# Will this change to a Trainium2 kernel pass its check?

The kernel runs 3 model parts in a row (tinystar, lstm, stablelm) on the 8 cores of one Trainium2 chip. It is written with Tile and Bass and kept as a source tree under src/, which a build step joins into one file. The check builds it, runs it in the instruction-level simulator with the race detector on, and compares the outputs with a reference. The source before the change passes.

## The change

~~~diff
--- a/src/duet.py
+++ b/src/duet.py
@@ -32,7 +32,7 @@
             s.done(s.pe, self.c.ident)
         return piece
     def by_step(self, n):
-        return lambda s: s.give(("inputs", n // 2), s.dve, cell.by_step(s, s.dve, self.ls, n // 2, n % 2))
+        return lambda s: s.give(("inputs", n // 2, n % 2), s.dve, cell.by_step(s, s.dve, self.ls, n // 2, n % 2))
     def own_inputs(self, i):
         def piece(s):
             s.sp.wait(s.dve, s.dve.n)
@@ -65,14 +65,14 @@
     def spread(self, g):
         return lambda s: self.decode.spread(s, g)
     def pieces(self):
-        low, high = (0, 1), (2, 3)
+        one = lambda n: self.drive(n // 2, range(4), (n % 2,))
         return (
-            (self.second_drive, self.by_step(2), self.by_step(3), self.own_inputs(0), self.turn(2), self.late(3), self.drive(1, low), self.turn(2)),
-            (self.drive(1, high), self.by_step(4), self.by_step(5), self.own_inputs(1), self.columns, self.late(3), self.drive(2, low)),
-            (self.product(0), self.drive(2, (2,)), self.first_rows, self.by_step(6), self.by_step(7), self.turn(2), self.late(3),
-             self.drive(2, (3,)), self.turned_rows(0), self.turn(3), self.warm(4)),
-            (self.drive(3, (0, 1, 2)), self.turn(1), self.statistics, self.late(3), self.own_inputs(2)),
-            (self.drive(3, (3,)), self.turn(3), self.late(3), self.own_inputs(3), self.own_columns, self.qkv(0), self.turn(1), self.warm(2)),
+            (self.second_drive, self.by_step(2), self.by_step(3), self.own_inputs(0), self.turn(2), self.late(3), one(2), self.turn(2)),
+            (one(3), self.by_step(4), self.turn(1), self.columns, self.late(3), self.own_inputs(1), one(4)),
+            (self.product(0), self.drive(2, (0, 1), (1,)), self.first_rows, self.by_step(5), self.turn(2), self.late(3), self.drive(2, (2, 3), (1,)),
+             self.turned_rows(0), self.turn(2), self.warm(4)),
+            (self.statistics, self.by_step(6), self.late(3), self.own_inputs(2), one(6)),
+            (self.by_step(7), self.turn(3), self.late(3), self.own_inputs(3), self.own_columns, self.qkv(0), one(7), self.turn(2)),
             (self.turn(4), self.late(4), self.qkv(1), self.turn(1), self.rotate, self.turn(1), self.warm(4)),
             (self.product(1), self.queries, self.decode.prepare, self.late(4), self.turn(4), self.scores(0), self.turned_rows(1), self.rows(0)),
             (self.late(4), self.product(2), self.exp, self.turn(4), self.scores(1), self.weigh(0), self.scores(2), self.rows(1), self.weigh(1),
@@ -83,7 +83,7 @@
         inputs = lambda n: lambda: start.send_inputs(ls, self.exchange, n)
         rows = lambda i: lambda: self.outputs.rows(self.exchange, ls, i)
         tokens = lambda: self.outputs.tokens(self.exchange, ls)
-        return ((inputs(4), inputs(5)), (inputs(6), inputs(7)), (lambda: gather(sl.x[:], ls.first[:]),), (), (rows(0),), (), (rows(1),),
+        return ((inputs(4),), (inputs(5), inputs(6)), (lambda: gather(sl.x[:], ls.first[:]), inputs(7)), (), (rows(0),), (), (rows(1),),
                 (rows(2), tokens))
     def run(self, outputs):
         self.outputs = outputs
@@ -98,16 +98,15 @@
             self.stream.pump(s, 2)
             self.keys.turn(s, 4)
         for n, (pieces, sends) in enumerate(zip(self.pieces(), self.sends())):
-            steps.run(lanes, arena, c, ls, n, self.exchange, pieces, sends)
+            steps.run(lanes, arena, c, ls, n, self.exchange, pieces, sends, n < 2)
             if n == 3:
                 norm.power(lanes, c, sl, self.exchange.cc.last_trigger)
                 with Section(lanes, "centre") as s:
                     heads.turned(s, arena, c, sl)
         self.mix()
+        outputs.rows(self.exchange, ls, 3)
         for half in range(2):
             self.exchange.gather(sl.mixall[half][:].rearrange("p r u b -> p r (u b)"), sl.mixt[half][:].rearrange("p u b -> p (u b)"))
-            if half == 0:
-                outputs.rows(self.exchange, ls, 3)
         outputs.store_tokens()
         for i in range(4):
             outputs.store_rows(i)
--- a/src/lstm/cell.py
+++ b/src/lstm/cell.py
@@ -16,12 +16,12 @@
     return n
 def drive(s, arena, c, p, i, quarters, steps=(0, 1)):
     nc = s.lanes.nc
-    s.claim(s.pe, ("inputs", i), ("gates", i % 2))
+    s.claim(s.pe, *(("inputs", i, t) for t in steps), ("gates", i % 2))
     for q in quarters:
         for t in steps:
             out = gate(arena, i, t, q)
             for k in range(FT):
-                nc.tensor.matmul(out, lhsT=p.w_in[:, k, q * P:(q + 1) * P], rhs=p.xs[i][:, t, k, :], start=i > 0 and q == IN and k == 0, stop=False,
+                nc.tensor.matmul(out, lhsT=p.w_in[:, k, q * P:(q + 1) * P], rhs=p.xs[i][:, t, k, :], start=i > 0 and t == 0 and q in (IN, OUT) and k == 0, stop=False,
                                  skip_group_check=True)
             last = nc.tensor.matmul(out, lhsT=p.b_in[:, q * P:(q + 1) * P], rhs=c.ones[:, 0:SEQS], start=False, stop=False, skip_group_check=True)
     s.pe.mark(last)
--- a/src/lstm/steps.py
+++ b/src/lstm/steps.py
@@ -1,6 +1,6 @@
 from src.common.order import Section
 from src.lstm import cell
-def run(lanes, arena, c, p, n, exchange, pieces, after):
+def run(lanes, arena, c, p, n, exchange, pieces, after, hold):
     i, t = divmod(n, 2)
     with Section(lanes, f"step{n}") as s:
         s.early(s.pe, arena.pairs[i % 2])
@@ -22,7 +22,7 @@
         s.sp.wait(s.pe, first)
         for piece in pieces:
             piece(s)
-    exchange.gather(p.state[i][:, t], p.send[t][:])
+    exchange.gather(p.state[i][:, t], p.send[t][:], hold=hold)
     for piece in after:
         piece()
 
~~~

## Review

The change moves drive and by_step pieces between steps, splits the inputs key by parity and alters a PSUM start flag. What does src/duet.py hold around the pieces?

~~~text
$ cat -n src/duet.py | sed -n '1,80p'
1	from src.common import norm
2	from src.common.order import Section
3	from src.common.types import Act
4	from src.common.warm import warm
5	from src.lstm import cell, project, start, steps
6	from src.lstm.config import EARLY
7	from src.stablelm import attend, heads, load, output
8	class Duet:
9	    def __init__(self, lanes, arena, c, ls, sl, keys, stream, exchange, ins, vectors):
10	        self.lanes, self.arena, self.c, self.ls, self.sl, self.stream, self.exchange = lanes, arena, c, ls, sl, stream, exchange
11	        self.keys, self.decode = keys, attend.Decode(lanes.nc, arena, c, sl)
12	        self.own, self.vectors, self.ins = lanes.dma(), vectors, ins
13	    def turn(self, n):
14	        return lambda s: self.keys.turn(s, n)
15	    def pump(self, n):
16	        return lambda s: self.stream.pump(s, n)
17	    def late(self, n):
18	        def piece(s):
19	            s.sp.wait(s.dve, s.dve.n)
20	            self.stream.pump(s, n)
21	        return piece
22	    def drive(self, i, quarters, step=(0, 1)):
23	        return lambda s: cell.drive(s, self.arena, self.c, self.ls, i, quarters, step)
24	    def second_drive(self, s):
25	        s.pe.wait(s.dve, s.dve.n)
26	        self.drive(0, range(4), (1,))(s)
27	    def columns(self, s):
28	        load.columns(s, self.arena, self.c, self.sl, 4)
29	    def warm(self, n):
30	        def piece(s):
31	            warm(s, self.arena, 5, self.c.ident[:], self.ls.w_back[:, 0, :], n)
32	            s.done(s.pe, self.c.ident)
33	        return piece
34	    def by_step(self, n):
35	        return lambda s: s.give(("inputs", n // 2), s.dve, cell.by_step(s, s.dve, self.ls, n // 2, n % 2))
36	    def own_inputs(self, i):
37	        def piece(s):
38	            s.sp.wait(s.dve, s.dve.n)
39	            project.own_columns(s, self.c, self.ls, i, self.own)
40	        return piece
41	    def product(self, i):
42	        return lambda s: project.product(s, self.arena, self.c, self.ls, i, 7)
43	    def turned_rows(self, i):
44	        return lambda s: project.turned(s, self.arena, self.c, self.ls, i, 7)
45	    def first_rows(self, s):
46	        project.first_rows(s, self.arena, self.c, self.ls, 6)
47	    def statistics(self, s):
48	        heads.statistics(s, self.sl)
49	    def own_columns(self, s):
50	        load.own_input(s, self.c, self.sl, self.own)
51	    def qkv(self, part):
52	        return lambda s: heads.project(s, self.arena, self.c, self.sl, part)
53	    def rotate(self, s):
54	        heads.rotate(s, self.sl)
55	    def queries(self, s):
56	        heads.spread(s, self.arena, self.c, self.sl, self.decode)
57	    def scores(self, g):
58	        return lambda s: self.decode.scores(s, g)
59	    def rows(self, *groups):
60	        return lambda s: self.decode.rows(s, *groups)
61	    def exp(self, s):
62	        self.c.table(s, Act.Exp)
63	    def weigh(self, g):
64	        return lambda s: self.decode.weigh(s, g)
65	    def spread(self, g):
66	        return lambda s: self.decode.spread(s, g)
67	    def pieces(self):
68	        low, high = (0, 1), (2, 3)
69	        return (
70	            (self.second_drive, self.by_step(2), self.by_step(3), self.own_inputs(0), self.turn(2), self.late(3), self.drive(1, low), self.turn(2)),
71	            (self.drive(1, high), self.by_step(4), self.by_step(5), self.own_inputs(1), self.columns, self.late(3), self.drive(2, low)),
72	            (self.product(0), self.drive(2, (2,)), self.first_rows, self.by_step(6), self.by_step(7), self.turn(2), self.late(3),
73	             self.drive(2, (3,)), self.turned_rows(0), self.turn(3), self.warm(4)),
74	            (self.drive(3, (0, 1, 2)), self.turn(1), self.statistics, self.late(3), self.own_inputs(2)),
75	            (self.drive(3, (3,)), self.turn(3), self.late(3), self.own_inputs(3), self.own_columns, self.qkv(0), self.turn(1), self.warm(2)),
76	            (self.turn(4), self.late(4), self.qkv(1), self.turn(1), self.rotate, self.turn(1), self.warm(4)),
77	            (self.product(1), self.queries, self.decode.prepare, self.late(4), self.turn(4), self.scores(0), self.turned_rows(1), self.rows(0)),
78	            (self.late(4), self.product(2), self.exp, self.turn(4), self.scores(1), self.weigh(0), self.scores(2), self.rows(1), self.weigh(1),
79	             self.turned_rows(2), self.scores(3), self.rows(2, 3), self.spread(0), self.spread(1)),
80	        )
~~~

Lines 1 to 80 of src/duet.py show the pieces that the change reorders, with by_step giving key ("inputs", n // 2) and second_drive driving pair 0, step 1, after a wait on s.dve.n. What do drive, by_step, gate and the cell steps in src/lstm/cell.py do, and which matmul carries the start flag?

~~~text
$ cat -n src/lstm/cell.py | sed -n '1,80p'
1	from src.common import moves
2	from src.common.types import P, Act, Alu
3	from src.lstm.config import CELL, FORGET, FT, IN, KT, OUT, SEQS
4	def gate(arena, i, t, q, n=1):
5	    bank = t if q < OUT else 1 - t
6	    return arena.bank(2 * (i % 2) + bank)[:, q * SEQS:(q + n) * SEQS]
7	def fold(s, p):
8	    both = p.w_in[:, 0:2, :]
9	    s.dve.mark(s.lanes.nc.vector.tensor_tensor(both, both, p.w_in[:, FT:KT, :], Alu.add))
10	    s.hand(s.dve, p.w_in)
11	def by_step(s, lane, p, i, t):
12	    src = p.xt[2 * i + t]
13	    view = src[:].rearrange("p r (f b) -> p f b r", f=FT)
14	    n = moves.copy(s, lane, p.xs[i][:, t].rearrange("p f (b r) -> p f b r", r=8), view)
15	    s.done(lane, p.xs[i], src)
16	    return n
17	def drive(s, arena, c, p, i, quarters, steps=(0, 1)):
18	    nc = s.lanes.nc
19	    s.claim(s.pe, ("inputs", i), ("gates", i % 2))
20	    for q in quarters:
21	        for t in steps:
22	            out = gate(arena, i, t, q)
23	            for k in range(FT):
24	                nc.tensor.matmul(out, lhsT=p.w_in[:, k, q * P:(q + 1) * P], rhs=p.xs[i][:, t, k, :], start=i > 0 and q == IN and k == 0, stop=False,
25	                                 skip_group_check=True)
26	            last = nc.tensor.matmul(out, lhsT=p.b_in[:, q * P:(q + 1) * P], rhs=c.ones[:, 0:SEQS], start=False, stop=False, skip_group_check=True)
27	    s.pe.mark(last)
28	    s.done(s.pe, p.w_in, p.b_in, p.xs[i], c.ones, arena.pairs[i % 2])
29	def back(s, arena, p, i, t, state):
30	    nc, counts = s.lanes.nc, []
31	    for q in range(4):
32	        for k in range(KT):
33	            last = nc.tensor.matmul(gate(arena, i, t, q), lhsT=p.w_back[:, k, q * P:(q + 1) * P], rhs=state[:, k, :],
34	                                    start=i + t == 0 and q in (IN, OUT) and k == 0, stop=k == KT - 1, skip_group_check=True)
35	            if (q, k) in ((IN, 0), (CELL, KT - 1), (OUT, KT - 1)):
36	                counts.append(s.pe.mark(last))
37	    s.done(s.pe, p.w_back, arena.pairs[i % 2])
38	    s.give(p.w_back.name, s.pe)
39	    return counts
40	def advance(s, arena, p, i, t, most, ready):
41	    nc = s.lanes.nc
42	    old, new = p.cell[t], p.cell[1 - t]
43	    flat = p.gate[:].rearrange("p q b -> p (q b)")
44	    s.act.wait(s.pe, most)
45	    sig = s.act.mark(nc.scalar.activation(flat[:, 0:CELL * SEQS], gate(arena, i, t, IN, 2), Act.Sigmoid))
46	    tan = s.act.mark(nc.scalar.activation(p.gate[:, CELL, :], gate(arena, i, t, CELL), Act.Tanh))
47	    s.dve.wait(s.act, sig)
48	    s.dve.mark(nc.vector.tensor_tensor(p.prod[:, 1, :], p.gate[:, FORGET, :], old[:], Alu.mult))
49	    s.dve.wait(s.act, tan)
50	    s.dve.mark(nc.vector.tensor_tensor(p.prod[:, 0, :], p.gate[:, IN, :], p.gate[:, CELL, :], Alu.mult))
51	    s.dve.wait_self()
52	    n = s.dve.mark(nc.vector.tensor_tensor(new[:], p.prod[:, 0, :], p.prod[:, 1, :], Alu.add))
53	    s.act.wait(s.pe, ready)
54	    out = s.act.mark(nc.scalar.activation(p.gate[:, OUT, :], gate(arena, i, t, OUT), Act.Sigmoid))
55	    s.give(("gates", i % 2), s.act, out)
56	    s.done(s.act, arena.pairs[i % 2])
57	    s.act.wait(s.dve, n)
58	    n = s.act.mark(nc.scalar.activation(p.prod[:, 0, :], new[:], Act.Tanh))
59	    s.dve.wait(s.act, n)
60	    s.hand(s.act, p.gate, p.prod, new)
61	    s.dve.mark(nc.vector.tensor_tensor(p.send[t][:], p.gate[:, OUT, :], p.prod[:, 0, :], Alu.mult))
62	    s.hand(s.dve, p.send[t])
63	    s.hand(s.dve, p.gate, p.prod, *p.cell, skip=1)
~~~

src/lstm/cell.py lines 4 to 6 put step t's OUT gate in the other bank of the pair, so the changed start flag, set at t == 0 for IN and OUT, falls in both banks; line 19 shows the claim and line 55 the give of the gates. How do claim, give, hand and done in src/common/order.py order accesses?

~~~text
$ cat -n src/common/order.py | sed -n '1,80p'
1	class Lane:
2	    def __init__(self, engine, sem):
3	        self.engine, self.sem, self.n, self.seen = engine, sem, 0, {}
4	    def mark(self, inst, by=1):
5	        inst.then_inc(self.sem, by)
6	        self.n += by
7	        return self.n
8	    def wait(self, other, n):
9	        if n > self.seen.get(other, 0):
10	            self.engine.wait_ge(other.sem, n)
11	            self.seen[other] = n
12	    def wait_self(self):
13	        self.wait(self, self.n)
14	class Lanes:
15	    def __init__(self, tc, dmas):
16	        nc = tc.nc
17	        self.tc, self.nc = tc, nc
18	        self.spare = [tc.alloc_semaphore(f"dma{i}") for i in range(dmas)]
19	        self.pe = Lane(nc.tensor, tc.alloc_semaphore("lane_pe"))
20	        self.act = Lane(nc.scalar, tc.alloc_semaphore("lane_act"))
21	        self.dve = Lane(nc.vector, tc.alloc_semaphore("lane_dve"))
22	        self.pool = Lane(nc.gpsimd, tc.alloc_semaphore("lane_pool"))
23	        self.sp = Lane(nc.sync, None)
24	        self.dmas = []
25	    def dma(self):
26	        lane = Lane(None, self.spare.pop(0))
27	        self.dmas.append(lane)
28	        return lane
29	class Section:
30	    def __init__(self, lanes, name):
31	        self.lanes, self.name, self.keys, self.credits, self.arrivals = lanes, name, {}, {}, {}
32	        self.ends, self.hands, self.banks = {}, [], {}
33	        self.pe, self.act, self.dve, self.pool, self.sp = lanes.pe, lanes.act, lanes.dve, lanes.pool, lanes.sp
34	    def _all(self):
35	        return [self.pe, self.act, self.dve, self.pool, self.sp, *self.lanes.dmas]
36	    def __enter__(self):
37	        for lane in self._all():
38	            lane.n, lane.seen = 0, {}
39	        self.guard = self.lanes.tc.tile_critical(name=self.name, done=self.keys)
40	        self.guard.__enter__()
41	        return self
42	    def done(self, lane, *tensors):
43	        self.banks.update({(lane, t.name): (lane.n, t) for t in tensors if t.name.startswith("banks")})
44	        self.ends.setdefault(lane, {}).update((t.name, t) for t in tensors if not t.name.startswith("banks"))
45	    def hand(self, lane, *tensors, skip=0):
46	        self.hands.append((lane, lane.n + skip, tensors))
47	    def early(self, lane, *tensors):
48	        lane.engine.clobber_nop([lane.engine.lower_ap(t[:]) for t in tensors])
49	    def give(self, what, lane, n=None):
50	        self.credits.setdefault(what, []).append((lane, lane.n if n is None else n))
51	    def claim(self, lane, *what):
52	        for one in what:
53	            for other, n in self.credits.pop(one, ()):
54	                lane.wait(other, n)
55	    def arrived(self, lane, tensor):
56	        for dma, n in self.arrivals.get(tensor.name, ()):
57	            lane.wait(dma, n)
58	    def load(self, lane, out, in_, *tensors, engine=None, run=None):
59	        cap = {"max_dma_last_dim": run} if run else {}
60	        n = lane.mark((engine or self.lanes.nc.sync).dma_start(out=out, in_=in_, **cap), 16)
61	        if tensors:
62	            self.done(lane, *tensors)
63	        return n
64	    def __exit__(self, *args):
65	        if args[0] is None:
66	            for (lane, _), (n, bank) in self.banks.items():
67	                self.keys.setdefault((lane.sem, n), []).append(bank[:])
68	            for lane, n, tensors in self.hands:
69	                self.keys.setdefault((lane.sem, min(n, lane.n)), []).extend(t[:] for t in tensors)
70	            for lane in self._all():
71	                if lane.n:
72	                    self.keys.setdefault((lane.sem, lane.n), []).extend(t[:] for t in self.ends.get(lane, {}).values())
73	        return self.guard.__exit__(*args)
~~~

The strongest hazard is now in the changed pieces: drive(2, (0, 1), (1,)) is traced ahead of by_step(5), so its claim finds no credit. Where in src are the xs tiles of the LSTM used, and where are the shared buffers and the arena's banks set?

~~~text
$ grep -rnE '\bxt\b|xsend|\bxs\b|\.state\b|\bsend\b|\.first\b|Exchange\(|pairs|EARLY' src
src/duet.py:6:from src.lstm.config import EARLY
src/duet.py:86:        return ((inputs(4), inputs(5)), (inputs(6), inputs(7)), (lambda: gather(sl.x[:], ls.first[:]),), (), (rows(0),), (), (rows(1),),
src/duet.py:91:        for n in range(EARLY):
src/tinystar/start.py:26:    s.done(s.act, p.maskt, arena.pairs[3])
src/tinystar/start.py:27:    s.done(s.pe, arena.pairs[3])
src/tinystar/start.py:43:        s.done(s.pe, arena.pairs[2], c.ident)
src/tinystar/start.py:44:        s.done(s.dve, arena.pairs[2])
src/tinystar/start.py:58:        s.done(s.pe, arena.pairs[2], c.ident)
src/tinystar/start.py:59:        s.done(s.dve, arena.pairs[2])
src/tinystar/project.py:29:    s.done(s.dve, arena.pairs[0])
src/tinystar/project.py:30:    s.done(s.pe, p.wkv[l], arena.pairs[0])
src/tinystar/project.py:47:            s.done(lane, arena.pairs[1 + n // 2])
src/tinystar/project.py:50:    s.done(s.pe, p.ht, *arena.pairs[1:])
src/tinystar/ffn.py:48:    pairs = arena.pairs
src/tinystar/ffn.py:57:        s.done(s.pe, p.mix, p.rows[l], c.ones, pairs[1], c.ident)
src/tinystar/ffn.py:58:        s.done(s.dve, pairs[1], *p.x)
src/tinystar/ffn.py:65:        s.done(s.pe, p.ht, p.xn, pairs[0], pairs[2], pairs[3])
src/tinystar/ffn.py:66:        s.done(s.act, p.ht, p.hid, p.vec[l], pairs[0], pairs[2], pairs[3])
src/tinystar/ffn.py:78:        s.done(s.pe, p.hid, p.rows[l], pairs[1], c.ident, c.ones)
src/tinystar/ffn.py:79:        s.done(s.dve, p.ht, p.vec[l], pairs[1], pairs[3], *p.x)
src/tinystar/attend.py:124:        s, p, (b01, b23, b45, b67) = self.s, self.p, self.arena.pairs
src/schedule.py:38:        tinystar_load.first(s, ins, c, ts, lanes.dma())
src/schedule.py:43:    buffers = [*(t[:] for t in (*ts.kvall, *ls.xt, *ls.state, sl.x, *sl.mixall, *sl.y2all)), *outputs.buffers()]
src/schedule.py:44:    with Exchange(tc, SENDS, buffers) as exchange:
src/common/norm.py:15:def power(lanes, c, p, send=None):
src/common/norm.py:16:    with lanes.tc.issue_after(send.ins) if send is not None else nullcontext():
src/common/warm.py:7:        s.done(s.pe, arena.pairs[bank // 2])
src/common/arena.py:28:        self.pairs = [nc.alloc_psum_tensor(f"banks{2 * i}{2 * i + 1}", [P, 1024], F32) for i in range(4)]
src/common/arena.py:36:        return self.pairs[i // 2][:, first:first + 512 * n]
src/lstm/config.py:6:EARLY = 4
src/lstm/start.py:6:    out = p.xsend[:].rearrange("p s f b -> p f s b")
src/lstm/start.py:13:        s.hand(lane, p.xsend)
src/lstm/start.py:14:        s.done(lane, arena.pairs[3])
src/lstm/start.py:16:    s.done(s.pe, p.y0, c.ident, arena.pairs[3])
src/lstm/start.py:18:    exchange.gather(p.xt[n][:], p.xsend[:, n].rearrange("p f b -> p (f b)"), hold=hold)
src/lstm/start.py:31:    s.done(s.pe, *p.h0, p.c0, p.b_row, c.ident, arena.pairs[2])
src/lstm/start.py:32:    s.done(s.dve, arena.pairs[2])
src/lstm/start.py:33:    s.done(s.act, p.cell[0], p.b_own, arena.pairs[2])
src/lstm/project.py:6:    src = p.xs[i][:, :, bass.ds(c.pid % FT, 1), :].rearrange("p t f b -> p t (f b)")
src/lstm/project.py:7:    s.load(lane, p.xown[:, 2 * i:2 * i + 2, :], src, p.xown, p.xs[i])
(84 lines in all)
~~~

src/schedule.py line 43 lists xt and state as shared buffers and src/lstm/project.py line 7 reads xs by DMA. Which setup, sends and memory order does src/schedule.py show?

~~~text
$ cat -n src/schedule.py | sed -n '1,75p'
1	from src.common.arena import Arena
2	from src.common.consts import Consts
3	from src.common.exchange import Exchange
4	from src.common.order import Lanes
5	from src.common.stream import RING, Stream
6	from src.duet import Duet
7	from src.outputs import Outputs
8	from src.lstm import load as lstm_load
9	from src.lstm import start as lstm_start
10	from src.lstm.config import STEPS
11	from src.lstm.plan import Plan as LstmPlan
12	from src.stablelm import load as stablelm_load
13	from src.stablelm.keys import Keys
14	from src.stablelm.plan import Plan as StablelmPlan
15	from src.tinystar import layers as tinystar
16	from src.tinystar import load as tinystar_load
17	from src.tinystar.plan import Plan as TinystarPlan
18	SENDS = 2 + STEPS + STEPS + 1 + 1 + STEPS // 2 + 2 + 2
19	DMAS = RING + 4
20	def all_loads(ins, c, ts, ls, sl):
21	    first, second = tinystar_load.loads(ins, ts, 0), tinystar_load.loads(ins, ts, 1)
22	    keys = stablelm_load.cache(sl.raw, ins["stablelm_k_past"])
23	    values = stablelm_load.cache(sl.values, ins["stablelm_v_past"])
24	    w_q, w_k, w_v, w_o = stablelm_load.weights(ins, sl)
25	    slots = ts.slots.tensors
26	    for i, load in enumerate(values[12:]):
27	        load.over(sl.keys[i])
28	    w_back, w_in, h0a, h0b, c0, *rest = lstm_load.loads(ins, c, ls)
29	    start = [c0.over(slots[6]), h0a.over(slots[0]), h0b.over(slots[1]), *rest]
30	    heads = [*(half.over(slots[0]) for half in w_q), *(half.over(slots[1]) for half in w_k)]
31	    return [*first, *second[:9], w_back, w_in, *second[9:], *keys[:4], *start, *heads, *keys[4:], *w_v, *values, *w_o]
32	def run(tc, ins, outs):
33	    nc = tc.nc
34	    arena, lanes = Arena(nc), Lanes(tc, DMAS)
35	    ts, ls, sl = TinystarPlan(arena), LstmPlan(arena), StablelmPlan(arena)
36	    stream = Stream(lanes)
37	    def first(s, c):
38	        tinystar_load.first(s, ins, c, ts, lanes.dma())
39	    c = Consts(lanes, arena, first)
40	    outputs = Outputs(nc, outs, c.pid)
41	    stream.add(all_loads(ins, c, ts, ls, sl))
42	    keys, vectors = Keys(sl), lanes.dma()
43	    buffers = [*(t[:] for t in (*ts.kvall, *ls.xt, *ls.state, sl.x, *sl.mixall, *sl.y2all)), *outputs.buffers()]
44	    with Exchange(tc, SENDS, buffers) as exchange:
45	        hand_over = lambda s, ready: lstm_start.turned(s, arena, c, ls, ready)
46	        tinystar.run(lanes, arena, c, ts, stream, exchange, ins, vectors, ls.y0, hand_over)
47	        Duet(lanes, arena, c, ls, sl, keys, stream, exchange, ins, vectors).run(outputs)
~~~

The earlier grep pointed to src/lstm/project.py lines 6 and 7 for the DMA that reads xs. Which tiles and banks do own_columns, first_rows, product and turned in that file use, and what do they wait for?

~~~text
$ cat -n src/lstm/project.py | sed -n '1,60p'
1	import concourse.bass as bass
2	from src.common import moves
3	from src.common.types import P, Alu
4	from src.lstm.config import FT, KT, SEQS
5	def own_columns(s, c, p, i, lane):
6	    src = p.xs[i][:, :, bass.ds(c.pid % FT, 1), :].rearrange("p t f b -> p t (f b)")
7	    s.load(lane, p.xown[:, 2 * i:2 * i + 2, :], src, p.xown, p.xs[i])
8	def product(s, arena, c, p, i, bank):
9	    nc = s.lanes.nc
10	    ps = arena.bank(bank)[:, 0:2 * SEQS]
11	    s.claim(s.pe, bank)
12	    for k in range(KT):
13	        last = nc.tensor.matmul(ps, lhsT=p.w_own[:, k, :], rhs=p.state[i][:, :, k, :], start=k == 0, stop=k == KT - 1)
14	    s.dve.wait(s.pe, s.pe.mark(last))
15	    n = s.dve.mark(nc.vector.scalar_tensor_tensor(p.yt[:].rearrange("p t b -> p (t b)"), ps, p.b_own[:, 0:1],
16	                                                  p.xown[:, 2 * i:2 * i + 2, :].rearrange("p t b -> p (t b)"), Alu.add, Alu.add))
17	    s.give(bank, s.dve)
18	    s.give("yt", s.dve, n)
19	    s.done(s.pe, p.w_own, p.state[i], arena.pairs[bank // 2])
20	    s.done(s.dve, p.yt, p.b_own, p.xown, arena.pairs[bank // 2])
21	def turned(s, arena, c, p, i, bank):
22	    ps = arena.bank16(bank)[0:SEQS, 0:2 * P]
23	    s.claim(s.pe, bank, "yt")
24	    n = moves.turn(s, c, ps, [p.yt[:, t, :] for t in range(2)])
25	    s.give(bank, s.act, moves.copy_after(s, s.act, p.y1[i][:].rearrange("p t u -> p (t u)"), ps, (s.pe, n)))
26	    s.done(s.pe, p.yt, c.ident, arena.pairs[bank // 2])
27	    s.hand(s.act, p.y1[i])
28	    s.done(s.act, arena.pairs[bank // 2])
29	def first_rows(s, arena, c, p, bank):
30	    ps = arena.bank16(bank)[:, 0:P]
31	    s.claim(s.pe, bank, "yt")
32	    n = moves.turn(s, c, ps, [p.yt[:].rearrange("p t b -> p (t b)")[:, 0:P]])
33	    s.give(bank, s.dve, moves.copy_after(s, s.dve, p.first[:], ps, (s.pe, n)))
34	    s.done(s.pe, p.yt)
35	    s.hand(s.dve, p.first)
~~~

src/schedule.py line 35 places the tiles in LstmPlan from lstm/plan.py. Where do xt, xs, xsend, state and send lie, one tile per step or shared?

~~~text
$ cat -n src/lstm/plan.py | sed -n '1,60p'
1	from src.common.types import BF16, F32, P
2	from src.lstm.config import FT, HID, KT, PER, SEQS, STEPS
3	class Plan:
4	    def __init__(self, arena):
5	        early = arena.region("act", skip=3072)
6	        self.xt = [early.take(f"ls_xt{n}", [P, 8, FT * PER], BF16) for n in range(STEPS)]
7	        act = arena.region("act", skip=12 * 1024)
8	        self.state = [act.take(f"ls_state{i}", [P, 2, KT, SEQS], BF16) for i in range(4)]
9	        self.h0t = act.take("ls_h0t", [P, KT, SEQS], BF16)
10	        self.xs = [act.take(f"ls_xs{i}", [P, 2, FT, SEQS], BF16) for i in range(4)]
11	        self.xown = act.take("ls_xown", [P, STEPS, SEQS], BF16)
12	        self.send = [act.take(f"ls_send{i}", [P, SEQS], BF16) for i in range(2)]
13	        self.cell = [act.take(f"ls_cell{i}", [P, SEQS], F32) for i in range(2)]
14	        self.gate = act.take("ls_gate", [P, 4, SEQS], F32)
15	        self.prod = act.take("ls_prod", [P, 2, SEQS], F32)
16	        self.xsend = act.take("ls_xsend", [P, STEPS, FT, PER], BF16)
17	        self.yt = act.take("ls_yt", [P, 2, SEQS], BF16)
18	        self.y1 = [act.take(f"ls_y1{i}", [SEQS, 2, P], BF16) for i in range(4)]
19	        self.y0 = arena.region("act", skip=46080).take("y0", [P, FT * P], BF16)
20	        const = arena.region("const", skip=11 * 1024)
21	        self.w_own = const.take("ls_w_own", [P, KT, P], BF16)
22	        self.b_in = const.take("ls_b_in", [1, 4 * P], BF16)
23	        self.b_own = const.take("ls_b_own", [P, 1], F32)
24	        raw = arena.region("raw")
25	        self.w_in = raw.take("ls_w_in", [P, KT, 4 * P], BF16)
26	        self.w_back = raw.take("ls_w_back", [P, KT, 4 * P], BF16)
27	        self.h0 = [arena.region("ring", skip=(8 + 9 * i) * 1024).take(f"ls_h0{i}", [SEQS, HID // 2], BF16) for i in range(2)]
28	        late = arena.region("ring", skip=62 * 1024)
29	        self.c0 = late.take("ls_c0", [SEQS, P], BF16)
30	        self.b_row = late.take("ls_b_row", [1, P], BF16)
31	        self.first = late.take("ls_first", [P, P], BF16)
~~~

src/lstm/plan.py lines 5 to 19 give each step its own xt and each pair its own xs in region act; nothing there shares xt among steps. The earlier grep pointed to src/common/arena.py lines 28 and 36 for the PSUM pairs. How does the arena place SBUF tiles and who may share an offset?

~~~text
$ cat -n src/common/arena.py | sed -n '1,60p'
1	from src.common.types import BF16, F32, P, U8
2	KB = 1024
3	SIZES = {F32: 4, BF16: 2, U8: 1}
4	REGIONS = {
5	    "const": (0, 17 * KB),
6	    "act": (17 * KB, 47616),
7	    "ring": (17 * KB + 47616, 63 * KB),
8	    "raw": (80 * KB + 47616, 16 * KB),
9	    "keys": (96 * KB + 47616, 64 * KB + 128),
10	}
11	END = 160 * KB + 47616 + 128
12	class Region:
13	    def __init__(self, arena, name, start, size):
14	        self.arena, self.name, self.at, self.end = arena, name, start, start + size
15	    def take(self, name, shape, dtype):
16	        size = SIZES[dtype]
17	        for n in shape[1:]:
18	            size *= n
19	        at = self.at
20	        self.at += -(-size // 32) * 32
21	        assert self.at <= self.end, f"{name} ends {self.at - self.end} bytes behind region {self.name}"
22	        return self.arena.place(name, shape, dtype, at)
23	class Arena:
24	    def __init__(self, nc):
25	        self.nc = nc
26	        self.base = -(-nc.sbuf_base // 32) * 32
27	        self.slab = nc.alloc_sbuf_tensor("arena", [P, END + 32], U8)
28	        self.pairs = [nc.alloc_psum_tensor(f"banks{2 * i}{2 * i + 1}", [P, 1024], F32) for i in range(4)]
29	    def place(self, name, shape, dtype, at):
30	        return self.nc.alloc_sbuf_tensor_at(name, list(shape), dtype, offset=self.base + at)
31	    def region(self, name, skip=0):
32	        start, size = REGIONS[name]
33	        return Region(self, name, start + skip, size - skip)
34	    def bank(self, i, n=1):
35	        first = i % 2 * 512
36	        return self.pairs[i // 2][:, first:first + 512 * n]
37	    def bank16(self, i, n=1):
38	        return self.bank(i, n).bitcast(BF16)
~~~

The region method in src/common/arena.py takes a name and a skip, so shared bytes come from repeated region calls. Offsets in src/lstm/plan.py depend on FT, PER, SEQS and KT, which the lines read so far do not give. What values do the config files and the type module hold for these names?

~~~text
$ grep -rnE '^[A-Z0-9_, ]+ = ' src
src/main.py:2:EIGHT = ("core_a", "core_b", "hbm")
src/tinystar/config.py:1:LAYERS = 2
src/tinystar/config.py:2:TOKENS, D, HEADS, E, FFN = 1024, 768, 12, 64, 3072
src/tinystar/config.py:3:KT = D // 128
src/tinystar/config.py:4:EPS = 1e-5
src/tinystar/config.py:5:SCALE = 0.125
src/tinystar/config.py:6:NEG = -1e30
src/tinystar/config.py:7:JT = 8
src/tinystar/config.py:8:PARTS = (slice(0, 512), slice(512, D))
src/tinystar/config.py:9:GROUPS, PER = 3, 4
src/tinystar/config.py:10:ROWS = 32
src/tinystar/config.py:11:G_A, B_A, G_M, B_M, B_UP, B_Q, B_KV = 0, 6, 12, 18, 24, 48, 60
src/tinystar/config.py:12:VECTORS = 61
src/tinystar/ffn.py:7:UP_BANKS = (4, 5, 0, 1, 4, 5)
src/tinystar/attend.py:6:FIRST = {3: 0, 2: 6, 1: 2, 0: 2}
src/tinystar/attend.py:7:LATER = {3: 0, 1: 2, 2: 0, 0: 2}
src/tinystar/attend.py:8:UNITS = ((6, 7), (4, 5), (3,), (2,), (1,), (0,))
src/schedule.py:18:SENDS = 2 + STEPS + STEPS + 1 + 1 + STEPS // 2 + 2 + 2
src/schedule.py:19:DMAS = RING + 4
src/common/arena.py:2:KB = 1024
src/common/arena.py:3:SIZES = {F32: 4, BF16: 2, U8: 1}
src/common/arena.py:4:REGIONS = {
src/common/arena.py:11:END = 160 * KB + 47616 + 128
src/common/stream.py:1:RING = 10
src/common/exchange.py:4:NODE = 128
src/common/types.py:2:F32, BF16, U8 = mybir.dt.float32, mybir.dt.bfloat16, mybir.dt.uint8
src/common/types.py:4:CORES = 8
src/common/types.py:5:P = 128
src/common/types.py:6:GROUPS = [list(range(CORES))]
src/lstm/config.py:1:STEPS, SEQS, HID = 8, 96, 1024
src/lstm/config.py:2:KT = HID // 128
src/lstm/config.py:3:FT = 6
src/lstm/config.py:4:FIRST_I, PER = 32, 12
src/lstm/config.py:5:IN, FORGET, CELL, OUT = range(4)
src/lstm/config.py:6:EARLY = 4
src/build.py:13:SRC = Path(__file__).resolve().parent
src/build.py:14:NAME = (SRC / "NAME").read_text().strip()
src/build.py:15:FUNCS = (ast.FunctionDef, ast.AsyncFunctionDef, ast.Lambda)
src/build.py:16:COMPS = (ast.ListComp, ast.SetComp, ast.DictComp, ast.GeneratorExp)
src/build.py:155:LOADED = {}
(55 lines in all)
~~~

The xs2 tile at act offset 30720 also depends on what lay there earlier. Which tinystar tiles does src/tinystar/plan.py place in region act over that offset?

~~~text
$ cat -n src/tinystar/plan.py | sed -n '1,50p'
1	from src.common.stream import Slots
2	from src.common.types import BF16, F32, P
3	from src.tinystar.config import B_Q, D, E, FFN, G_M, GROUPS, JT, KT, LAYERS, PARTS, VECTORS
4	class Plan:
5	    def __init__(self, arena):
6	        act = arena.region("act")
7	        self.x = [act.take(f"ts_x{h}", [P, part.stop - part.start], F32) for h, part in enumerate(PARTS)]
8	        self.kvall = [act.take("ts_kvall0", [P, 8, P], BF16)]
9	        self.wkv = [act.take("ts_wkv0", [P, KT, P], BF16)]
10	        act = arena.region("act", skip=12 * 1024)
11	        self.kvall.append(act.take("ts_kvall1", [P, 8, P], BF16))
12	        self.wkv.append(act.take("ts_wkv1", [P, KT, P], BF16))
13	        self.xn = act.take("ts_xn", [P, D], BF16)
14	        self.ht = act.take("ts_ht", [P, KT, P], BF16)
15	        self.qt = act.take("ts_qt", [P, GROUPS, 512], BF16)
16	        self.kt = act.take("ts_kt", [P, JT, P], BF16)
17	        self.kv = act.take("ts_kv", [P, P], BF16)
18	        self.vrow = act.take("ts_vrow", [P, JT, P], BF16)
19	        self.vt = act.take("ts_vt", [P, JT, E + 2], BF16)
20	        self.st = act.take("ts_st", [P, 2, 6], F32)
21	        self.mv = act.take("ts_mv", [P, 2], F32)
22	        self.rstd = act.take("ts_rstd", [P, 1], F32)
23	        self.top = act.take("ts_top", [P, 12], BF16)
24	        self.pt = [act.take(f"ts_pt{i}", [P, 512], BF16) for i in range(4)]
25	        self.inv = act.take("ts_inv", [P, 4], F32)
26	        self.quotient = act.take("ts_quotient", [P, 4, E], BF16)
27	        self.mix = act.take("ts_mix", [P, KT, P], BF16)
28	        self.hid = act.take("ts_hid", [P, FFN // P, P], BF16)
29	        self.tokens = arena.region("act", skip=37 * 1024).take("ts_tokens", [P, D], BF16)
30	        const = arena.region("const", skip=2048)
31	        self.mask = const.take("ts_mask", [P, 2 * P], BF16)
32	        late = arena.region("act", skip=43904)
33	        assert act.at <= late.at
34	        self.maskt = late.take("ts_maskt", [P, 2, P], BF16)
35	        self.rows = [const.take(f"ts_rows{l}", [1, 2 * D], BF16) for l in range(LAYERS)]
36	        self.vrows = [const.take(f"ts_vrows{l}", [VECTORS - B_Q, P], BF16) for l in range(LAYERS)]
37	        self.vec16 = [const.take(f"ts_vec16{l}", [P, G_M], BF16) for l in range(LAYERS)]
38	        self.other16 = [const.take(f"ts_other16{l}", [P, B_Q - G_M], BF16) for l in range(LAYERS)]
39	        self.vec = [const.take(f"ts_vec{l}", [P, VECTORS], F32) for l in range(LAYERS)]
40	        ring = arena.region("ring")
41	        self.slots = Slots([ring.take(f"ts_w{i}", [P, 6, D], BF16) for i in range(7)])
~~~

The tile offsets place step 1 of ls_xs2 at act 31872, over ts_quotient and ts_mix, so stale bytes exist there. Does any simulator file state that overlapping SBUF tensors track which tensor last wrote a byte?

~~~text
$ grep -rnE 'alloc_sbuf_tensor_at|[Uu]ninitiali[sz]ed|last (wrote|written)|now (another|other)|overlapping (tensor|alloc|memory)|no longer (hold|own)|(reads?|read of) .*(another|other) (tensor|tile|allocation)' lib/concourse
(library or docs, not printed)
~~~

The grep pointed to bass_interp_rust.pyi lines 461 and 462. Its comment gives a check of reads that is on by default: reading unwritten bytes, or bytes of another tensor, raises. Which reads does that default cover, in lines 445 to 470?

~~~text
$ cat -n lib/concourse/bass_interp_rust.pyi | sed -n '440,480p'
(library or docs, not printed)
~~~

The stub's comment on check_uninitialized_reads gives True as the default, under which a read of unwritten bytes, or of another tensor's, raises; the comment has this check switched off where a run does not put its data values to the test. Step 1 of ls_xs2 is read by a drive traced ahead of by_step(5), over bytes of ts_quotient and ts_mix. Does the run of the changed kernel stop at that read?

## Verdict

1. Before, src/duet.py line 71 traced by_step(4) and by_step(5) in step 1, ahead of every drive(2, ...).
2. The change leaves by_step(4) in step 1 and, in step 2, traces product(0), drive(2, (0, 1), (1,)), first_rows, then by_step(5).
3. That drive reads p.xs[2][:, 1] (cell.py line 24). Its claim of ("inputs", 2, 1) finds no credit, because by_step(5) gives it later and claim pops only existing credits (order.py lines 51 to 54). PE does not wait.
4. DVE's by_step(5) follows first_rows, whose copy waits on a PE count after the drive (project.py lines 32 and 33). The write is ordered after the read, so this is likely no data race but a read too early.
5. By plan offsets, ls_xs2 starts at act 30720 and step 1 at 30720 + 1152 = 31872, over ts_quotient and ts_mix. by_step(4) wrote only step 0. With check_uninitialized_reads at its default, True, the interpreter raises on a read of unwritten bytes or another tensor's (bass_interp_rust.pyi lines 461 to 465).
6. PSUM starts at t == 0 for IN and OUT reach both banks (cell.py lines 4 to 6), so the flag change likely holds.
7. Open: the position of stream.pump against turn(1) in step 1, and the moved outputs.rows. The drive weighs most: bad read.

Forecast: bad read.

## The check

~~~text
tile_stack_tinystar_lstm_stablelm.py: 35 modules, 1617 lines
E   concourse.bass_interp.WorkerFailure: Worker process crashed during simulation: 3 (exit code 1), 6 (exit code 1), 8 (exit code 1)
E   Worker 3 raised RuntimeError: Attempt to read data for sbuf tensor timed_kernel/ls_xs2_154 (id: 67) accessed memory that's potentially conflicting with
E     - timed_kernel/ts_quotient_116 (debug: Some(OpDebugInfo(OpDebugInfoData { op_name: None, tensorizer_id: None, filename: Some("tile_stack_tinystar_lstm_stablelm.py"), lineno: Some(40), bass_funcname: Some("common_arena__Arena.place"), kernel_name: Some("test_tile_stack_tinystar_lstm_stablelm:timed_kernel"), 
E    [len(self.mem_ids) = 191]
E   caused by RuntimeError: in instruction I-2413: OpDebugInfo(OpDebugInfoData { op_name: None, tensorizer_id: None, filename: Some("tile_stack_tinystar_lstm_stablelm.py"), lineno: Some(317), bass_funcname: Some("lstm_cell__drive"), kernel_name: Some("test_tile_stack_tinystar_lstm_stablelm:timed_kernel"), 
E   (The other workers' errors are in this exception's `raised`, and on stderr.)
1 failed
~~~

## Finding the cause

The run answered yes: workers 3, 6 and 8 crashed, and worker 3 names ls_xs2 against ts_quotient in lstm_cell__drive. The trace left the key loads open. Which exact lines does the changed src/duet.py hold in pieces?

~~~text
$ cat -n src/duet.py | sed -n '64,90p'
64	        return lambda s: self.decode.weigh(s, g)
65	    def spread(self, g):
66	        return lambda s: self.decode.spread(s, g)
67	    def pieces(self):
68	        one = lambda n: self.drive(n // 2, range(4), (n % 2,))
69	        return (
70	            (self.second_drive, self.by_step(2), self.by_step(3), self.own_inputs(0), self.turn(2), self.late(3), one(2), self.turn(2)),
71	            (one(3), self.by_step(4), self.turn(1), self.columns, self.late(3), self.own_inputs(1), one(4)),
72	            (self.product(0), self.drive(2, (0, 1), (1,)), self.first_rows, self.by_step(5), self.turn(2), self.late(3), self.drive(2, (2, 3), (1,)),
73	             self.turned_rows(0), self.turn(2), self.warm(4)),
74	            (self.statistics, self.by_step(6), self.late(3), self.own_inputs(2), one(6)),
75	            (self.by_step(7), self.turn(3), self.late(3), self.own_inputs(3), self.own_columns, self.qkv(0), one(7), self.turn(2)),
76	            (self.turn(4), self.late(4), self.qkv(1), self.turn(1), self.rotate, self.turn(1), self.warm(4)),
77	            (self.product(1), self.queries, self.decode.prepare, self.late(4), self.turn(4), self.scores(0), self.turned_rows(1), self.rows(0)),
78	            (self.late(4), self.product(2), self.exp, self.turn(4), self.scores(1), self.weigh(0), self.scores(2), self.rows(1), self.weigh(1),
79	             self.turned_rows(2), self.scores(3), self.rows(2, 3), self.spread(0), self.spread(1)),
80	        )
81	    def sends(self):
82	        ls, sl, gather = self.ls, self.sl, self.exchange.gather
83	        inputs = lambda n: lambda: start.send_inputs(ls, self.exchange, n)
84	        rows = lambda i: lambda: self.outputs.rows(self.exchange, ls, i)
85	        tokens = lambda: self.outputs.tokens(self.exchange, ls)
86	        return ((inputs(4),), (inputs(5), inputs(6)), (lambda: gather(sl.x[:], ls.first[:]), inputs(7)), (), (rows(0),), (), (rows(1),),
87	                (rows(2), tokens))
88	    def run(self, outputs):
89	        self.outputs = outputs
90	        lanes, arena, c, ls, sl = self.lanes, self.arena, self.c, self.ls, self.sl
~~~

The failing message is about step 1 of ls_xs2; the raw key loads behind turn(1) are still open. Where in src are pump calls?

~~~text
$ grep -rnE 'pump\(|return \[|Load\(|loads\(|slots\.(load|halves)' src
src/duet.py:15:    def pump(self, n):
src/duet.py:16:        return lambda s: self.stream.pump(s, n)
src/duet.py:20:            self.stream.pump(s, n)
src/duet.py:98:            self.stream.pump(s, 2)
src/duet.py:122:            self.stream.pump(s, len(self.stream.loads) - self.stream.sent)
src/outputs.py:10:        return [self.y0[:, :, :], *(t[:, :, :] for t in self.y1)]
src/tinystar/start.py:34:        stream.pump(s, 2)
src/tinystar/project.py:64:        stream.pump(s, loads)
src/tinystar/ffn.py:55:        stream.pump(s, loads[0])
src/tinystar/ffn.py:67:        stream.pump(s, loads[1])
src/tinystar/ffn.py:77:        stream.pump(s, loads[2])
src/tinystar/attend.py:133:        stream.pump(s, loads)
src/tinystar/load.py:10:    return Load(p.wkv[l], (p.wkv[l][:, :, 0:E], view("tinystar_w_k")), (p.wkv[l][:, :, E:P], view("tinystar_w_v")))
src/tinystar/load.py:51:    loads = [p.slots.load(view("tinystar_w_q")), p.slots.halves(w_o[0], w_o[1])]
src/tinystar/load.py:52:    return loads + [p.slots.load(up[:, :, b * D:(b + 1) * D]) for b in range(4)] + [p.slots.load(down[b]) for b in range(4)]
src/tinystar/load.py:53:def loads(ins, p, l):
src/tinystar/load.py:54:    return [key_value_weights(ins, p, l), *blocks(ins, p, l)]
src/schedule.py:20:def all_loads(ins, c, ts, ls, sl):
src/schedule.py:21:    first, second = tinystar_load.loads(ins, ts, 0), tinystar_load.loads(ins, ts, 1)
src/schedule.py:28:    w_back, w_in, h0a, h0b, c0, *rest = lstm_load.loads(ins, c, ls)
src/schedule.py:31:    return [*first, *second[:9], w_back, w_in, *second[9:], *keys[:4], *start, *heads, *keys[4:], *w_v, *values, *w_o]
src/schedule.py:41:    stream.add(all_loads(ins, c, ts, ls, sl))
src/common/stream.py:18:        return Load(t, (t[:], view), run=1536)
src/common/stream.py:22:        return Load(load.tensor, (load.tensor[0:half], low), (load.tensor[half:], high), run=1536)
src/common/stream.py:33:    def pump(self, s, n=1):
src/common/order.py:35:        return [self.pe, self.act, self.dve, self.pool, self.sp, *self.lanes.dmas]
src/lstm/load.py:7:    return Load(w, *((w[:, :, q * P:(q + 1) * P], view[:, q, bass.ds(pid, 1), :, :].rearrange("p c k u -> p (c k) u")) for q in range(4)))
src/lstm/load.py:10:def loads(ins, c, p):
src/lstm/load.py:12:    b_in = Load(p.b_in, *((p.b_in[:, q * P:(q + 1) * P], bias[:, q, bass.ds(c.pid, 1), :].rearrange("o c u -> o (c u)")) for q in range(4)))
src/lstm/load.py:16:    h0 = [Load(t, (t[:], ins["lstm_h0"][:, i * HID // 2:(i + 1) * HID // 2])) for i, t in enumerate(p.h0)]
src/lstm/load.py:17:    return [gate_columns(c.pid, p.w_back, ins["lstm_w_back"]), gate_columns(c.pid, p.w_in, ins["lstm_w_in"]), *h0, Load(p.c0, (p.c0[:], c0)),
src/lstm/load.py:18:            Load(p.b_row, (p.b_row[:], b_row)), b_in, Load(p.w_own, (p.w_own[:], w_own))]
src/build.py:152:        return [x.decode() for x in lines]
src/stablelm/load.py:35:    return [Load(t, (t[:], view(CHUNK * i)), run=512) for i, t in enumerate(tensors)]
src/stablelm/load.py:39:    return [[Load(t, (t[:, ks], view(name, ks))) for ks in halves] for t, name in zip((*p.w, p.w_o), "qkvo")]
src/stablelm/heads.py:6:    return [x[:, h * 512:(h + 1) * 512] for h in range(2)]
~~~

The message printed by the run names one instruction, I-2413, with workers 3, 6 and 8. Does check.log hold other errors of the workers, such as another tensor or another line?

~~~text
$ grep -rnE 'Attempt to read|in instruction|RaceCondition|SemaphoreRace|uninitialized' check.log
18:RuntimeError: in instruction I-2413: OpDebugInfo(OpDebugInfoData { op_name: None, tensorizer_id: None, filename: Some("tile_stack_tinystar_lstm_stablelm.py"), lineno: Some(317), bass_funcname: Some("lstm_cell__drive"), kernel_name: Some("test_tile_stack_tinystar_lstm_stablelm:timed
34:RuntimeError: Attempt to read data for sbuf tensor timed_kernel/ls_xs2_154 (id: 67) accessed memory that's potentially conflicting with
38:RuntimeError: in instruction I-2413: OpDebugInfo(OpDebugInfoData { op_name: None, tensorizer_id: None, filename: Some("tile_stack_tinystar_lstm_stablelm.py"), lineno: Some(317), bass_funcname: Some("lstm_cell__drive"), kernel_name: Some("test_tile_stack_tinystar_lstm_stablelm:timed
54:RuntimeError: Attempt to read data for sbuf tensor timed_kernel/ls_xs2_154 (id: 67) accessed memory that's potentially conflicting with
58:RuntimeError: in instruction I-2413: OpDebugInfo(OpDebugInfoData { op_name: None, tensorizer_id: None, filename: Some("tile_stack_tinystar_lstm_stablelm.py"), lineno: Some(317), bass_funcname: Some("lstm_cell__drive"), kernel_name: Some("test_tile_stack_tinystar_lstm_stablelm:timed
74:RuntimeError: Attempt to read data for sbuf tensor timed_kernel/ls_xs2_154 (id: 67) accessed memory that's potentially conflicting with
91:E   Worker 3 raised RuntimeError: Attempt to read data for sbuf tensor timed_kernel/ls_xs2_154 (id: 67) accessed memory that's potentially conflicting with
94:E   caused by RuntimeError: in instruction I-2413: OpDebugInfo(OpDebugInfoData { op_name: None, tensorizer_id: None, filename: Some("tile_stack_tinystar_lstm_stablelm.py"), lineno: Some(317), bass_funcname: Some("lstm_cell__drive"), kernel_name: Some("test_tile_stack_tinystar_lstm_
~~~

Lines 72 and 73 of src/duet.py hold the pieces of step 2, and each read error in check.log names ls_xs2 in instruction I-2413. The pump grep lists the calls without most of tinystar's counts, so the key loads stay open. Does the drive read valid bytes once it is traced after by_step(5)?

The message names a read of ls_xs2 that meets bytes of ts_quotient, in lstm_cell__drive. Line 72 of src/duet.py traces drive(2, (0, 1), (1,)) ahead of by_step(5). At that point only by_step(4), in line 71, has written ls_xs2, and it wrote step 0. The drive claims ("inputs", 2, 1), but by_step(5) gives that credit later in the section, so claim finds nothing and PE does not wait. PE therefore reads step 1 of ls_xs2, which starts at act offset 31872, while ts_quotient holds 31712 to 32224. The change set this off by moving by_step(5) from step 1 to step 2, behind a drive that needs it. Tracing the drive after by_step(5) lets the claim find the credit and wait on DVE.

~~~diff
--- a/src/duet.py
+++ b/src/duet.py
@@ -69,7 +69,7 @@
         return (
             (self.second_drive, self.by_step(2), self.by_step(3), self.own_inputs(0), self.turn(2), self.late(3), one(2), self.turn(2)),
             (one(3), self.by_step(4), self.turn(1), self.columns, self.late(3), self.own_inputs(1), one(4)),
-            (self.product(0), self.drive(2, (0, 1), (1,)), self.first_rows, self.by_step(5), self.turn(2), self.late(3), self.drive(2, (2, 3), (1,)),
+            (self.product(0), self.first_rows, self.by_step(5), self.drive(2, (0, 1), (1,)), self.turn(2), self.late(3), self.drive(2, (2, 3), (1,)),
              self.turned_rows(0), self.turn(2), self.warm(4)),
             (self.statistics, self.by_step(6), self.late(3), self.own_inputs(2), one(6)),
             (self.by_step(7), self.turn(3), self.late(3), self.own_inputs(3), self.own_columns, self.qkv(0), one(7), self.turn(2)),
~~~

The read of ls_xs2 should now find bytes that by_step(5) wrote, because the drive's claim waits on DVE. The check likely passes; the remaining doubt is the order of key loads against turn(1) in step 1 and the moved outputs.rows.

~~~text
tile_stack_tinystar_lstm_stablelm.py: 35 modules, 1617 lines
Relative error of output 0 in the simulator: 4.513e-03
Relative error of output 1 in the simulator: 4.837e-03
Relative error of output 2 in the simulator: 5.944e-03
1 passed
~~~

## Why

In step 2 the change traced `drive(2, (0, 1), (1,))` ahead of `by_step(5)` in src/duet.py line 72. The drive reads step 1 of `ls_xs2`, which `by_step(5)` writes on DVE. `claim` waits on credits already given (src/common/order.py lines 51 to 54), and that of `("inputs", 2, 1)` was given later, so the claim added no wait. The run stopped in `lstm_cell__drive`: the read of `ls_xs2` met memory of `ts_quotient`, which by the plans' offsets overlaps that half.

Moving this drive behind `first_rows` and `by_step(5)`, with nothing else altered, passed. The pair of runs bears out the order; it does not separate the traced position from the wait that the claim then adds.

In these runs, the drive traced ahead of the `by_step` that fills its input failed, and drives traced behind theirs held.

Read before the verdict: src/duet.py:1-80, src/lstm/cell.py:1-80, src/common/order.py:1-80, src/schedule.py:1-75, src/lstm/project.py:1-60, src/lstm/plan.py:1-60, src/common/arena.py:1-60, src/tinystar/plan.py:1-50, lib/concourse/bass_interp_rust.pyi:440-480.
